# Will this change to a Trainium2 kernel pass its check?

The kernel runs 3 model parts in a row (switch, bloom560, glmedge) on the 8 cores of one Trainium2 chip. It is written with Tile and Bass and kept as a source tree under src/, which a build step joins into one file. The check builds it, runs it in the instruction-level simulator with the race detector on, and compares the outputs with a reference. The source before the change passes.

## The change

~~~diff
--- a/src/bloom560/attention.py
+++ b/src/bloom560/attention.py
@@ -4,6 +4,7 @@
     order = [(0, range(0, 4)), (1, range(0, 4)), (0, range(4, 8)), (1, range(7, 3, -1))]
     units = [(h, i, 128 * i + 128) for h, tiles in order for i in tiles]
     on_dve = (1, 3, 5, 7, 9, 13)
+    fill = range(10, 16)
     def __init__(self, k, projections):
         super().__init__(k)
         a, self.projections = k.a, projections
--- a/src/common/exchange.py
+++ b/src/common/exchange.py
@@ -66,7 +66,8 @@
         pieces = lambda rows: rows.rearrange("r j f -> r (j f)").rearrange("r (c e) -> c r e", e=2048)
         sync = self.k.nc.sync
         if len(self.parts) > 1:
-            sync.dma_start(out=rows[:, 1:, :, :], in_=every[:, 1:, :, :])
+            out, in_ = (x.rearrange("b r j f -> (r j) b f") for x in (rows[:, 1:, :, :], every[:, 1:, :, :]))
+            sync.dma_start(out=out, in_=in_)
             return
         for b in range(4):
             sync.dma_start(out=pieces(rows[b, 1:, :, :]), in_=pieces(every[b, 1:, :, :]))
--- a/src/common/softmax.py
+++ b/src/common/softmax.py
@@ -14,6 +14,7 @@
 class Units:
     key = values = s = p = pt = nat = negm = rec = back = None
     units = on_dve = ()
+    fill = ()
     def __init__(self, k):
         self.k, self.t, self.last = k, {}, len(self.units) - 1
     def wait(self, engine, *key):
@@ -32,6 +33,8 @@
         if u >= 2:
             self.wait(nc.tensor, "max", u - 2)
         out = k.a.bank(2 * (u % 2), 2)
+        if u in self.fill:
+            warm(k, 2 * (u % 2), 1)
         for x in range(0, n, 512):
             last = nc.tensor.matmul(out[:, x : min(n, x + 512)], self.q(head, tile), self.key[:, x : min(n, x + 512)], start=True, stop=True)
         self.t["score", u] = k.pe, k.pe(last)
--- a/src/switch/sections.py
+++ b/src/switch/sections.py
@@ -96,19 +96,20 @@
         masked = route.masks(k)
         outproj.begin(k)
         touch(k, pe="wo1", act="sent", dve="h1", bank=6, spare=5)
+        counted = route.count(k, masked)
         outproj.project_own(k, 0)
-        counted = route.count(k, masked)
+        route.sender(k, counted)
         outproj.project_own(k, 1)
-        route.sender(k, counted)
+        route.gated(k)
+        ready = route.receiver(k)
         outproj.select(k, outproj.project_shared(k))
         finished(k, k.act, "sent")
         finished(k, k.dve, "sent")
-        warm(k, 6, 4)
+        warm(k, 6, 2)
         rows = columns.turn_rest(k, a.bank(7)[:, 420:])
+        route.turn(k, ready)
+        columns.copy_rest(k, a.bank(7)[:, 420:], rows)
         warm(k, 6, 6)
-        route.gated(k)
-        route.turn(k, route.receiver(k))
-        columns.copy_rest(k, a.bank(7)[:, 420:], rows)
 def expert(k):
     nc, a = k.nc, k.a
     with section(
@@ -119,7 +120,6 @@
         pool="hid1 alibi2",
     ):
         touch(k, pe="compact", act="hc relu1", dve="hid1", spare=5)
-        warm(k, 6, 2)
         tail = k.pool(nc.gpsimd.memset(a.hid1[:, :, experts.SLOTS :], 0.0))
         rest(k, "sent")
         got_down = load.load_expert(k, "down")
@@ -131,5 +131,5 @@
         for _ in aside:
             pass
         experts.expand(k, hid, experts.down(k, hid, tail, got_down))
-        warm(k, 2, 8)
+        warm(k, 2, 4)
 
~~~

## Review

The diff reorders calls in a section of src/switch/sections.py: route.gated and route.receiver now run before outproj.select, route.sender before outproj.project_own(k, 1), and route.turn before the section's last warm. The question for these lines is which tiles, banks and pools that section declares and which engine waits it places around the moved calls.

~~~text
$ cat -n src/switch/sections.py | sed -n '60,136p'
60	        for i in range(4, 8):
61	            x.square(i)
62	        x.rstd(2)
63	        x.rstd(3)
64	        for i in range(4, 8):
65	            x.scale(i)
66	            if i % 2:
67	                x.turn(i // 2)
68	        k.dve.wait(nc.gpsimd, k.dve.n)
69	        ones = k.pool(nc.gpsimd.memset(a.v1[:, :, :, 64:65], 1.0))
70	        late = constants.build(k)
71	        k.pool.wait(nc.gpsimd, k.pool(nc.gpsimd.memset(a.got1a[:], 0.0)))
72	        k.pool.wait(nc.gpsimd, k.pool(nc.gpsimd.memset(a.wo1[64:128, 4:8, :], 0.0)))
73	        prepare.zero(k)
74	        keys = [qkv.keys(k, 0, first_k, on_act=True)]
75	        queries = qkv.queries(k, 0, first_q, on_act=True)
76	        for b in range(3):
77	            x.out(1, b)
78	        second_k = qkv.project(k, qkv.K, 1, x)
79	        k.pool.wait(nc.vector, first)
80	        own = qkv.own(k, 0, queries)
81	        keys.append(qkv.keys(k, 1, second_k, on_act=True))
82	        for ticket in got_b:
83	            nc.vector.wait_ge(*ticket)
84	        k.pool.wait(nc.tensor, got_w[qkv.V])
85	        attention.Attention(k, x, ones, {0: [*keys, (k.dve, own)]}, late).run()
86	def dispatch(k):
87	    a = k.a
88	    with section(
89	        k, "switch_dispatch",
90	        pe="ps ident selg compact xo got1a got1b wo1 sel h1 zeros below mown owner mine ones split blocks nrowb six eight sloperow",
91	        act="ps zeros junk_s rr h1",
92	        dve="ps gown mown rank sel pos16 selg gall mall sums mine owner split nrow nrowb cnt row16 val compact count comb expand h1 rr colv ba2 bx2",
93	    ):
94	        rest(k, "mix1b")
95	        bloom_load.load_qkv(k)
96	        masked = route.masks(k)
97	        outproj.begin(k)
98	        touch(k, pe="wo1", act="sent", dve="h1", bank=6, spare=5)
99	        outproj.project_own(k, 0)
100	        counted = route.count(k, masked)
101	        outproj.project_own(k, 1)
102	        route.sender(k, counted)
103	        outproj.select(k, outproj.project_shared(k))
104	        finished(k, k.act, "sent")
105	        finished(k, k.dve, "sent")
106	        warm(k, 6, 4)
107	        rows = columns.turn_rest(k, a.bank(7)[:, 420:])
108	        warm(k, 6, 6)
109	        route.gated(k)
110	        route.turn(k, route.receiver(k))
111	        columns.copy_rest(k, a.bank(7)[:, 420:], rows)
112	def expert(k):
113	    nc, a = k.nc, k.a
114	    with section(
115	        k, "switch_experts",
116	        pe="ps sent_in compact hc w_e_gate w_e_up hid1 w_e_down expand eo zeros",
117	        act="ps zeros colv hc relu1 eo back wraw2 wqkv2",
118	        dve="ps colv cnt ncmax flag hc relu1 hid1 eo back alibi2 wqkv2 wext2",
119	        pool="hid1 alibi2",
120	    ):
121	        touch(k, pe="compact", act="hc relu1", dve="hid1", spare=5)
122	        warm(k, 6, 2)
123	        tail = k.pool(nc.gpsimd.memset(a.hid1[:, :, experts.SLOTS :], 0.0))
124	        rest(k, "sent")
125	        got_down = load.load_expert(k, "down")
126	        bloom_load.load_out_projection(k)
127	        bloom_load.load_up(k, (0, 1))
128	        ready = experts.compaction(k)
129	        aside = chain(prepare.alongside(k), route.overflow(k))
130	        hid = experts.gate_up(k, ready, aside)
131	        for _ in aside:
132	            pass
133	        experts.expand(k, hid, experts.down(k, hid, tail, got_down))
134	        warm(k, 2, 8)
~~~

The section declares PE, ACT and DVE tiles; columns.turn_rest is handed bank 7 from column 420, and route.gated, receiver and turn stand after it in the old order. From the hunk names route.count, sender, gated, receiver and turn: which engines, banks and waits do these use?

~~~text
$ cat -n src/switch/route.py | sed -n '1,80p'
1	import concourse.bass as bass
2	from src.common.arena import BF
3	from src.common.kernel import ALU, AX, src
4	from src.switch.config import SLOTS, WINDOW
5	def load_gates(k):
6	    g, st, a = k.ins["switch_gates"], k.stream, k.a
7	    st.load(a.gall, a.gall[:], g[:, :].rearrange("(p i) c -> p i c", i=8))
8	    st.load(a.gown, a.gown[:], src(g, k.pid_sp * 256, (2048, 4), (8, 32), (1, 8)))
9	def masks(k):
10	    a, v, dve = k.a, k.nc.vector, k.dve
11	    v.tensor_scalar(a.mown[:], a.gown[:], 0.0, None, op0=ALU.not_equal)
12	    dve.wait(v, dve(v.tensor_scalar(a.mall[:], a.gall[:], 0.0, None, op0=ALU.not_equal)))
13	    dve.wait(v, dve(v.tensor_reduce(a.sums[:], a.mall[:].rearrange("p i c -> p c i"), axis=AX.X, op=ALU.add)))
14	    v.tensor_copy(a.mine[:, 0:1], a.sums[:, bass.ds(k.pid, 1)])
15	    return dve(v.tensor_tensor(a.split[:], a.owner[:, :, 0:8], a.sums[:].unsqueeze(1).broadcast_to([128, 8, 8]), op=ALU.mult))
16	def count(k, masked):
17	    nc, a, ps = k.nc, k.a, k.a.bank(7)
18	    k.dve.wait(nc.tensor, masked)
19	    nc.tensor.matmul(ps[:, 0:8], a.below[:], a.mown[:], start=True, stop=True)
20	    nc.tensor.matmul(ps[:, 16:17], a.owner[:].rearrange("p d j -> p (d j)"), a.mine[:, 0:1], start=True, stop=True)
21	    return k.pe(nc.tensor.matmul(ps[0:1, 64:128], a.ones[:, 0:1], a.split[:].rearrange("p r c -> p (r c)"), start=True, stop=True))
22	def sender(k, counted):
23	    nc, a, v, dve, pe, ps = k.nc, k.a, k.nc.vector, k.dve, k.pe, k.a.bank(7)
24	    pe.wait(v, counted)
25	    dve(v.tensor_copy(a.nrowb[:, 0:1], ps[:, 16:17]))
26	    v.tensor_copy(a.nrow[:, 0:1], ps[:, 16:17])
27	    v.tensor_copy(a.cnt[0:1, :], ps[0:1, 64:128])
28	    ranks = dve(v.scalar_tensor_tensor(a.rank[:], ps[:, 0:8], 1.0, a.mown[:], op0=ALU.add, op1=ALU.mult))
29	    dve.wait(nc.tensor, ranks)
30	    before = pe(nc.tensor.matmul(ps[:, 17:18], a.blocks[:], a.nrowb[:, 0:1], start=True, stop=True))
31	    dve.wait(v, ranks)
32	    dve.wait(v, dve(v.tensor_scalar(a.rank[:], a.rank[:], -1.0, None, op0=ALU.add)))
33	    wide = lambda x: x.unsqueeze(2).broadcast_to([128, 8, 16])
34	    for h in range(2):
35	        sel, pos = a.sel[:, h, :].rearrange("p (c j) -> p c j", c=8), a.pos16[:, h, :].unsqueeze(1).broadcast_to([128, 8, 16])
36	        last = v.tensor_tensor(sel, wide(a.rank[:]), pos, op=ALU.is_equal)
37	    dve(last)
38	    pe.wait(v, before)
39	    dve(v.tensor_copy(a.nrow[:, 1:2], ps[:, 17:18]))
40	def gated(k):
41	    a, v = k.a, k.nc.vector
42	    for h in range(2):
43	        sel, selg = (x[:, h, :].rearrange("p (c j) -> p c j", c=8) for x in (a.sel, a.selg))
44	        last = v.tensor_tensor(selg, sel, a.gown[:].unsqueeze(2).broadcast_to([128, 8, 16]), op=ALU.mult)
45	    return k.dve(last)
46	def receiver(k):
47	    a, v, dve = k.a, k.nc.vector, k.dve
48	    dve.wait(v, dve.n)
49	    v.tensor_scalar(a.val[:, 0, :], a.row16[:], a.nrow[:, 0:1], None, op0=ALU.is_lt)
50	    dve.wait(v, dve(v.tensor_scalar(a.val[:, 1, :], a.row16[:], a.nrow[:, 1:2], 1.0, op0=ALU.add, op1=ALU.add)))
51	    dve.wait(v, dve(v.tensor_tensor(a.val[:, 0, :], a.val[:, 0, :], a.val[:, 1, :], op=ALU.mult)))
52	    dve.wait(v, dve(v.tensor_scalar(a.val[:, 0, :], a.val[:, 0, :], -1.0, None, op0=ALU.add)))
53	    v.tensor_scalar(a.compact[:, 0, :], a.count[:], a.val[:, 0, 0:1], None, op0=ALU.is_equal)
54	    return dve(v.tensor_scalar(a.compact[:, 1, :], a.count[:], a.val[:, 0, 1:2], None, op0=ALU.is_equal))
55	def overflow(k):
56	    a, v, dve = k.a, k.nc.vector, k.dve
57	    one = lambda i: a.ncmax[0:1, i : i + 1]
58	    dve.wait(v, dve.n)
59	    v.tensor_reduce(one(9), a.cnt[0:1, :], axis=AX.X, op=ALU.max)
60	    dve.wait(v, dve(v.tensor_reduce(a.ncmax[0:1, 0:8], a.cnt[0:1, :].rearrange("p (r c) -> p c r", c=8), axis=AX.X, op=ALU.add)))
61	    dve.wait(v, dve(v.tensor_reduce(one(8), a.ncmax[0:1, 0:8], axis=AX.X, op=ALU.max)))
62	    dve.wait(v, dve(v.tensor_scalar(one(8), one(8), float(SLOTS), None, op0=ALU.is_gt)))
63	    dve.wait(v, dve(v.tensor_scalar(one(9), one(9), float(WINDOW), None, op0=ALU.is_gt)))
64	    dve.wait(v, dve(v.tensor_tensor(one(10), one(8), one(9), op=ALU.max)))
65	    dve(v.tensor_copy(a.flag[0:1, 0:1], one(10)))
66	    yield
67	def turn(k, ready):
68	    nc, a, v = k.nc, k.a, k.nc.vector
69	    bank = a.bank(7, dtype=BF)
70	    k.dve.wait(nc.tensor, ready)
71	    for h in range(2):
72	        nc.tensor.transpose(bank[:, 128 * h : 128 * h + 128], a.selg[:, h, :], a.ident[:])
73	        for s in range(2):
74	            last = nc.tensor.transpose(bank[:, 256 + 256 * s + 128 * h : 384 + 256 * s + 128 * h], a.compact[:, h, 128 * s : 128 * s + 128], a.ident[:])
75	    k.pe.wait(v, k.pe(last))
76	    v.tensor_copy(a.comb[:].rearrange("p h t -> p (h t)"), bank[:, 0:256])
77	    k.dve(v.tensor_copy(a.expand[:].rearrange("p s h t -> p (s h t)"), bank[:, 256:768]))
~~~

Counting, sender and turn share bank 7, and gated (lines 40 to 45) reads sel with no wait of its own, though sender writes sel at line 36. The diff puts only outproj.project_own(k, 1) between sender and gated, where select and columns.turn_rest, among others, stood before. What DVE waits do project_own and select of outproj place, and which tiles do they touch?

~~~text
$ cat -n src/switch/outproj.py | sed -n '1,75p'
1	from src.common.arena import BF
2	from src.common.kernel import ACTF, ALU
3	from src.common.norm import mean_square
4	from src.common.warm import warm
5	from src.switch.config import D, EPS
6	WIDE = ((0, 512), (512, 768))
7	def begin(k):
8	    for lo, hi in WIDE:
9	        k.nc.tensor.matmul(k.a.ps[:, lo:hi], k.a.ident[:], k.a.xo[:, lo:hi], start=True, stop=False)
10	def project_own(k, i):
11	    lo, hi = WIDE[i]
12	    for r in range(8):
13	        k.nc.tensor.matmul(k.a.ps[:, lo:hi], k.a.got1a[:, r, :], k.a.wo1[:, r, lo:hi], start=False, stop=r == 7)
14	def project_shared(k):
15	    nc, a = k.nc, k.a
16	    ticks = []
17	    for lo, hi in WIDE:
18	        for r in range(8):
19	            rows = slice(64 * (r % 2), 64 * (r % 2) + 64)
20	            last = nc.tensor.matmul(a.ps[rows, lo:hi], a.got1b[64:128, r, :], a.wo1[64:128, r // 2, lo:hi], start=False, stop=r >= 6, skip_group_check=True)
21	        ticks.append(k.pe(last))
22	    return ticks
23	def select(k, ticks):
24	    nc, a, pe, act, dve = k.nc, k.a, k.pe, k.act, k.dve
25	    v, s = nc.vector, nc.scalar
26	    for i, (lo, hi) in enumerate(WIDE):
27	        pe.wait(s, ticks[i])
28	        squared = act(mean_square(nc, s, a.junk_s[:, lo:hi], a.ps[:, lo:hi], D, a.rr[:, i : i + 1]))
29	        if i == 0:
30	            act.wait(v, squared)
31	            first = dve(v.tensor_scalar(a.rr[:, 0:1], a.rr[:, 0:1], EPS, None, op0=ALU.add))
32	    act.wait(s, squared)
33	    dve.wait(s, first)
34	    act.wait(s, act(s.activation(a.rr[:, 1:2], a.rr[:, 1:2], ACTF.Ln, bias=a.rr[:, 0:1])))
35	    rstd = act(s.activation(a.rr[:, 0:1], a.rr[:, 1:2], ACTF.Exp, scale=-0.5))
36	    warm(k, 6, 4)
37	    act.wait(v, rstd)
38	    act.wait(s, rstd)
39	    wide = dve(v.tensor_scalar_mul(a.h1[:, 0:512], a.ps[:, 0:512], a.rr[:, 0:1]))
40	    act.wait(nc.tensor, act(s.activation(a.h1[:, 512:D], a.ps[:, 512:D], ACTF.Copy, scale=a.rr[:, 0:1])))
41	    for lo, hi in WIDE[::-1]:
42	        if lo == 0:
43	            dve.wait(nc.tensor, wide)
44	        for h, eng, c, copy in ((1, v, dve, v.tensor_copy), (0, s, act, s.copy)):
45	            rows = a.ps[:, 1024 * (h + 1) + lo : 1024 * (h + 1) + hi]
46	            pe.wait(eng, pe(nc.tensor.matmul(rows, a.sel[:, h, :], a.h1[:, lo:hi], start=True, stop=True)))
47	            c(copy(a.sent[:, h, lo:hi], rows))
~~~

In project_own lines 10 to 13 hold PE matmuls without DVE waits; select waits on PE, ACT and DVE tickets before its sel matmuls (lines 27 to 46). Open: sel from sender line 36 to gated; bank 7 and bank 6; the fill warm; the merged exchange DMA. The call k.dve.wait appears in route.py (lines 18 and 70): where are the wait helper, warm, touch and finished defined?

~~~text
$ grep -rnE 'def (wait|warm|touch|finished|rest|turn_rest|copy_rest|section|bank|__call__)\(|detect_race|race_det' src
src/switch/front.py:15:    def wait(self, engine, *key):
src/common/warm.py:2:def warm(k, bank, n):
src/common/warm.py:6:def touch(k, pe="", act="", dve="", bank=7, spare=6):
src/common/arena.py:31:    def bank(self, b, n=1, dtype=F32):
src/common/stream.py:28:def rest(k, name):
src/common/order.py:6:    def __call__(self, ins, by=1):
src/common/order.py:10:    def wait(self, engine, tick):
src/common/order.py:16:def finished(k, counter, *names):
src/common/order.py:19:def section(k, name, **uses):
src/common/columns.py:29:def turn_rest(k, out):
src/common/columns.py:36:def copy_rest(k, out, tick):
src/common/softmax.py:19:    def wait(self, engine, *key):
~~~

The grep placed the ticket's __call__ and wait, finished and section in src/common/order.py. Does a ticket's wait become an explicit semaphore instruction on the engine, and does anything in that file add a wait between two instructions of one engine, such as sender line 36 and gated line 44?

~~~text
$ cat -n src/common/order.py | sed -n '1,60p'
1	from contextlib import contextmanager
2	class Counter:
3	    def __init__(self, tc, name, engine):
4	        self.sem, self.engine, self.n = tc.alloc_semaphore(name), engine, 0
5	        self.seen = {}
6	    def __call__(self, ins, by=1):
7	        ins.then_inc(self.sem, by)
8	        self.n += by
9	        return self.n
10	    def wait(self, engine, tick):
11	        if tick > self.seen.get(engine, 0):
12	            engine.wait_ge(self.sem, tick)
13	            self.seen[engine] = tick
14	    def reset(self):
15	        self.n, self.seen = 0, {}
16	def finished(k, counter, *names):
17	    k.early.setdefault((counter.sem, counter.n), []).extend(getattr(k.a, x)[:] for x in names)
18	@contextmanager
19	def section(k, name, **uses):
20	    counters = dict(pe=k.pe, act=k.act, dve=k.dve, pool=k.pool)
21	    for c in counters.values():
22	        c.reset()
23	    k.stream.reset()
24	    k.early, done = {}, {}
25	    with k.tc.tile_critical(name=name, done=done):
26	        yield
27	        for which, names in uses.items():
28	            c = counters[which]
29	            assert c.n, (name, which)
30	            done.setdefault((c.sem, c.n), []).extend(getattr(k.a, x)[:] for x in names.split())
31	        for key, tensors in (*k.early.items(), *k.stream.done.items()):
32	            done.setdefault(key, []).extend(tensors)
~~~

The ticket waits that route.py places by hand raise a question for the docs: what do they say about a later instruction of the same engine reading what an earlier one writes, and in which file?

~~~text
$ grep -rnE 'same engine|same-engine|in.order|pipelin|race' docs
(library or docs, not printed)
~~~

order.py line 12 shows a wait is an explicit wait_ge and the file adds none within an engine; the docs grep, a list cut at 40 of 190 lines, mainly from docs/SKILL.md and docs/trainium-docs/trace-analysis.md, gave no rule. SKILL.md names bass_interp.py for the simulator. Which lib lines say whether the race detector orders instructions of one engine, for sel of line 36 and gated line 44?

~~~text
$ grep -rnE '(race.*(same.engine|engine|pipeline|in.order|semaphore))|((same.engine|in.order|drain).*race)' lib/concourse
(library or docs, not printed)
~~~

The grep pointed to race_detector.py line 24 and bass_interp.py line 2868 in lib/concourse; those lines did not state the rule yet. Reading race_detector.py from its head: does the detector treat a write and a later read on one engine, without a semaphore wait, as ordered?

~~~text
$ cat -n lib/concourse/race_detector.py | sed -n '1,80p'
(library or docs, not printed)
~~~

Another changed place is Units in softmax.py with a fill warm in the score bank, and warm was listed in src/common/warm.py: what does warm write and read, and where is zeros placed?

~~~text
$ grep -rnE 'def warm|zeros|matmul\(k\.a\.bank|warm\(k|fill|self.wait\(|load_rows|\.parts|self\.t\["(score|max|exp|p|turn)' src
src/bloom560/sections.py:15:        pe="ps comb back_in ident z2 zeros vrows vquads wraw2 ba2 wext2 bx2",
src/bloom560/sections.py:16:        act="ps zeros y0b mv2 z2t",
src/bloom560/sections.py:20:        k.act.wait(k.nc.scalar, k.act(k.nc.scalar.activation(k.a.y0b[:, 767:768], k.a.zeros[:, 0:1], ACTF.Copy)))
src/bloom560/sections.py:21:        warm(k, 4, 2)
src/bloom560/sections.py:30:        pe="ps ident wqkv2 zall2_0 zall2_1 vt2 qa2 qb2 k2 p2 pt2 v2 nat2 zeros",
src/bloom560/sections.py:31:        act="ps zeros bias2 qa2 vt2 v2 s2 negm2 p2 pt2 mix2",
src/bloom560/sections.py:38:        warm(k, 3, 10)
src/bloom560/sections.py:48:        pe="ps zeros ones brow2 ident y0b got2 wo2 z3 hid2 wu2_0 wu2_1 wu2_2 wu2_3 wd2_0 wd2_1",
src/bloom560/sections.py:49:        act="ps zeros mv2 shift2 z3 colv hid2 cols",
src/bloom560/sections.py:56:        warm(k, 2, 4)
src/bloom560/sections.py:92:        pe="ps zeros ident hid2 pr_0 pr_1 wd2_0 wd2_1 wd2_2 wd2_3",
src/bloom560/sections.py:102:        warm(k, 3, 10)
src/bloom560/front.py:30:    warm(k, 4, 12)
src/bloom560/outproj.py:25:    warm(k, 3, 5)
src/bloom560/prepare.py:25:        last = g.affine_select(out=out, in_=out, pattern=[[-1, 1024]], compare_op=ALU.is_ge, fill=-BIG, base=896, channel_multiplier=1)
src/switch/experts.py:44:def down(k, hid, zeros, got):
src/switch/experts.py:46:    k.pool.wait(nc.tensor, zeros)
src/switch/sections.py:14:        pe="ps ident zeros six x1all h1t w_raw qa1 qb1 k1 p1 pt1 v1 nat1 flip",
src/switch/sections.py:23:        warm(k, 3, 12)
src/switch/sections.py:44:        warm(k, 3, 5)
src/switch/sections.py:90:        pe="ps ident selg compact xo got1a got1b wo1 sel h1 zeros below mown owner mine ones split blocks nrowb six eight sloperow",
src/switch/sections.py:91:        act="ps zeros junk_s rr h1",
src/switch/sections.py:106:        warm(k, 6, 4)
src/switch/sections.py:108:        warm(k, 6, 6)
src/switch/sections.py:116:        pe="ps sent_in compact hc w_e_gate w_e_up hid1 w_e_down expand eo zeros",
src/switch/sections.py:117:        act="ps zeros colv hc relu1 eo back wraw2 wqkv2",
src/switch/sections.py:122:        warm(k, 6, 2)
src/switch/sections.py:134:        warm(k, 2, 8)
src/switch/front.py:30:            self.wait(s, "square", i)
src/switch/front.py:35:        self.wait(v, "rstd", i // 2)
src/switch/front.py:40:            self.wait(nc.tensor, "scale", i)
src/switch/front.py:43:                self.wait(nc.tensor, "out", 0, c | 1)
src/switch/front.py:52:        self.wait(eng, "turned", n, b)
src/switch/outproj.py:36:    warm(k, 6, 4)
src/schedule.py:34:        parts = [(a.parts3_0[:], a.part3_0[:]), (a.parts3_1[:], a.part3_1[:])]
src/common/warm.py:2:def warm(k, bank, n):
src/common/warm.py:5:        k.nc.tensor.matmul(out, k.a.zeros[:, 0:128], k.a.zeros[:], start=True, stop=True)
src/common/warm.py:9:        nc.tensor.matmul(k.a.bank(bank)[0:1, 0:1], column(name), k.a.zeros[:, 0:1], start=True, stop=True)
src/common/warm.py:14:            last = eng.activation(cell, k.a.zeros[rows, 0:1], ACTF.Copy) if eng is nc.scalar else eng.memset(cell, 0.0)
src/common/constants.py:14:    ("zeros", [512], BF),
(76 lines in all)
~~~

race_detector.py is a Rust re-export, so its lines did not show the rule within one engine; warm (warm.py lines 2 to 5) is a matmul of zeros into the given bank, and zeros is in the PE list at bloom560/sections.py line 30. From the softmax hunk: does the fill warm write the score bank after its readers finished, and what does wait do?

~~~text
$ cat -n src/common/softmax.py | sed -n '1,76p'
1	from src.common.arena import BF
2	from src.common.kernel import ACTF, ALU
3	from src.common.warm import warm
4	COLUMNS = (slice(0, 65), slice(65, 130))
5	def spread(half, i, n, turned):
6	    if n == 4:
7	        return [(half.rearrange("p s (b j) -> p b s j", b=2), turned.rearrange("p (b s j) -> p b s j", b=2, s=8))]
8	    pairs, at = [], 0
9	    while n:
10	        m, b, s = 2 - i % 2 if n > 1 else 1, i // 2, 4 * (i % 2)
11	        pairs.append((half[:, s : s + 4 * m, 32 * b : 32 * b + 32], turned[:, at : at + 128 * m].rearrange("p (s j) -> p s j", j=32)))
12	        i, n, at = i + m, n - m, at + 128 * m
13	    return pairs
14	class Units:
15	    key = values = s = p = pt = nat = negm = rec = back = None
16	    units = on_dve = ()
17	    def __init__(self, k):
18	        self.k, self.t, self.last = k, {}, len(self.units) - 1
19	    def wait(self, engine, *key):
20	        counter, tick = self.t[key]
21	        counter.wait(engine, tick)
22	    def place(self, u):
23	        return self.units[u][1] % 4
24	    def mixed(self, u):
25	        return (6 + u // 4 % 2 if u < self.last else 7 - u // 4 % 2), self.place(u)
26	    def halves(self, u):
27	        n = self.units[u][2] // 128
28	        mid = (n + 1) // 2 if u == self.last else n
29	        return [(i, lo, hi, bank) for i, lo, hi, bank in ((0, 0, mid, 4 + u % 2), (1, mid, n, 0)) if lo < hi]
30	    def score(self, u):
31	        k, nc, (head, tile, n) = self.k, self.k.nc, self.units[u]
32	        if u >= 2:
33	            self.wait(nc.tensor, "max", u - 2)
34	        out = k.a.bank(2 * (u % 2), 2)
35	        for x in range(0, n, 512):
36	            last = nc.tensor.matmul(out[:, x : min(n, x + 512)], self.q(head, tile), self.key[:, x : min(n, x + 512)], start=True, stop=True)
37	        self.t["score", u] = k.pe, k.pe(last)
38	    def maximum(self, u):
39	        k, v, (head, tile, n) = self.k, self.k.nc.vector, self.units[u]
40	        self.wait(v, "score", u)
41	        if u >= 2:
42	            self.wait(v, "exp", u - 2, 0)
43	        self.t["max", u] = k.dve, k.dve(v.tensor_tensor_reduce(
44	            out=self.s[:, u % 2, 0:n], in0=k.a.bank(2 * (u % 2), 2)[:, 0:n], in1=self.bias(head, tile, n), scale=-1.0, scalar=3.0e38,
45	            op0=ALU.add, op1=ALU.min, accum_out=self.negm[:, u : u + 1],
46	        ))
47	    def exp(self, u):
48	        k, s = self.k, self.k.nc.scalar
49	        self.wait(s, "max", u)
50	        if u >= 2:
51	            self.wait(s, "turn", u - 2, 0)
52	        for i, lo, hi, _ in self.halves(u):
53	            x = slice(128 * lo, 128 * hi)
54	            self.t["exp", u, i] = k.act, k.act(s.activation(self.p[:, u % 2, x], self.s[:, u % 2, x], ACTF.Exp, bias=self.negm[:, u : u + 1], scale=-1.0))
55	    def turn(self, u, only=slice(None)):
56	        k, nc = self.k, self.k.nc
57	        for i, lo, hi, bank in self.halves(u)[only]:
58	            self.wait(nc.tensor, "exp", u, i)
59	            if u >= 2:
60	                self.wait(nc.tensor, *(("max", u - 1) if i else ("copy", u - 2, 0)))
61	            for j in range(lo, hi):
62	                last = nc.tensor.transpose(k.a.bank(bank, dtype=BF)[:, 128 * (j - lo) : 128 * (j - lo) + 128], self.weights(self.p[:, u % 2, :], j), k.a.ident[:])
63	            self.t["turn", u, i] = k.pe, k.pe(last)
64	    def copy(self, u):
65	        k, nc = self.k, self.k.nc
66	        on_dve = u in self.on_dve or u == self.last
67	        eng, c, copy = (nc.vector, k.dve, nc.vector.tensor_copy) if on_dve else (nc.scalar, k.act, nc.scalar.copy)
68	        for i, lo, hi, bank in self.halves(u):
69	            self.wait(eng, "turn", u, i)
70	            if u >= 2 and not i:
71	                self.wait(eng, "mix", u - 2)
72	            self.t["copy", u, i] = c, c(copy(self.pt[:, u % 2, 128 * lo : 128 * hi], k.a.bank(bank, dtype=BF)[:, 0 : 128 * (hi - lo)]))
73	    def mix(self, u):
74	        k, nc, (bank, place), taken = self.k, self.k.nc, self.mixed(u), COLUMNS[self.units[u][0]]
75	        if u % 4 == 0 and u >= 8:
76	            self.wait(nc.tensor, "sent", u - 8)
~~~

score's max wait (lines 32 to 33) precedes the fill warm, so the reader of that bank, maximum of u-2 (line 44), is done; unit widths of tiles 4 to 7 exceed 512, so line 36 rewrites the warm bytes. From the exchange hunk: what shapes have rows and every, and who waits on that DMA?

~~~text
$ cat -n src/common/exchange.py | sed -n '22,82p'
22	        n = len(first) + len(moves)
23	        swap_now(k, cc, first, cc.sems, moves)
24	        between()
25	        swap_now(k, cc, second, cc.sems[n:])
26	def swap_now(k, cc, pairs, sems, moves=()):
27	    for arm in k.tc.SwitchCoreId([mybir.EngineType.Pool], n=128):
28	        peer, back = (get_cc_xor_peer_info(x, 1, node_id_4=arm.node_id_4) for x in (arm.logical, arm.logical ^ 1))
29	        for (out, in_), sem in zip(pairs, sems):
30	            cc.remote_dma(out, in_, remote_sem=sem, pid=peer.peer_pid, routing_id=peer.peer_routing_id, dma_engine_mask=peer.peer_dma_mask)
31	        for (out, _), sem in zip(pairs, sems):
32	            cc.wait_inc(sem, back.peer_dma_mask.bit_count(), acquire=[out])
33	        move(cc, arm, moves, sems[len(pairs) :])
34	def on_rank0(k, work, *engines):
35	    for arm in k.tc.SwitchCoreId([mybir.EngineType.SP, *engines], n=128):
36	        if arm.logical % 8 == 0:
37	            work()
38	def send_to_rank0(k, cc, moves, sems):
39	    for arm in k.tc.SwitchCoreId([mybir.EngineType.Pool], n=128):
40	        move(cc, arm, moves, sems)
41	def move(cc, arm, moves, sems):
42	    rank = arm.logical % 8
43	    if rank:
44	        peer = get_cc_xor_peer_info(arm.logical, rank, node_id_4=arm.node_id_4)
45	        for (part, _, place), sem in zip(moves, sems):
46	            cc.remote_dma(place(rank), part, remote_sem=sem, pid=peer.peer_pid, routing_id=peer.peer_routing_id, dma_engine_mask=peer.peer_dma_mask)
47	    else:
48	        masks = [get_cc_xor_peer_info(arm.logical ^ r, r, node_id_4=arm.node_id_4).peer_dma_mask for r in range(1, 8)]
49	        for (_, every, _), sem in zip(moves, sems):
50	            cc.wait_inc(sem, sum(mask.bit_count() for mask in masks), acquire=[every])
51	class Rows:
52	    def __init__(self, k, tiles, out):
53	        rows, at, self.k, self.parts = out[:, :].rearrange("(b r j) f -> b r j f", b=4, r=8), 0, k, []
54	        for tile in tiles:
55	            n = tile.shape[1]
56	            self.parts.append((tile, k.nc.dram_tensor(f"{tile.name}_all", [4, 8, 32, n], BF), rows[:, :, :, at : at + n]))
57	            at += n
58	    def own(self):
59	        for tile, _, rows in self.parts:
60	            self.k.nc.sync.dma_start(out=rows[:, 0, :, :], in_=tile[:])
61	    def moves(self, i=0):
62	        tile, every, _ = self.parts[i]
63	        return [(tile[:], every[:, :, :, :], lambda rank: every[:, rank, :, :])]
64	    def store(self, i=0):
65	        _, every, rows = self.parts[i]
66	        pieces = lambda rows: rows.rearrange("r j f -> r (j f)").rearrange("r (c e) -> c r e", e=2048)
67	        sync = self.k.nc.sync
68	        if len(self.parts) > 1:
69	            sync.dma_start(out=rows[:, 1:, :, :], in_=every[:, 1:, :, :])
70	            return
71	        for b in range(4):
72	            sync.dma_start(out=pieces(rows[b, 1:, :, :]), in_=pieces(every[b, 1:, :, :]))
73	class Blocks:
74	    def __init__(self, k, tiles, out):
75	        self.k, self.tiles, self.out = k, tiles, out
76	    def own(self):
77	        for tile, _, cols in self.tiles:
78	            self.k.nc.scalar.dma_start(out=self.out[0:16, cols], in_=tile[0:16, :])
79	    def moves(self):
80	        place = lambda every: lambda rank: every[16 * rank : 16 * rank + 16, :]
81	        return [(tile[0:16, :], every[:, :], place(every)) for tile, every, _ in self.tiles]
82	    def store(self):
~~~

Lines 53 to 56 and 69 show both sides of the DMA with the axes b, r, j, f, so the diff's rearrange permutes source and target alike; the waiter on it was not shown. One open point is the engine rule, which the detector's re-exports do not state: what do the docs say of same-engine accesses, as with sel in sender line 36 and gated line 44?

~~~text
$ grep -rnE '([Ss]ame[ -]engine|own engine|one engine).*(\brac(e|es|y)\b|RAW|hazard|semaphore|wait|pipeline|overlap|in order)' docs
(library or docs, not printed)
~~~

On the engine question, 01-bass.md line 203 says waits within one engine are often needed. gated has no such wait in the new order. Open, undecided by read lines: columns.turn_rest internals and the waiter of the merged DMA. Does the check report a race on sel?

## Verdict

1. The change moves route.gated and route.receiver ahead of outproj.select, changes warm counts, adds fill warms and merges axes of a DMA.
2. sel: sender writes it on DVE (route.py 36) and increments at 37; gated reads it on DVE (44) with no wait. Formerly select stood between: its PE matmul reads sel (outproj.py 46) after PE waited for later DVE or ACT tickets (39 to 43), and DVE waited on that matmul. That carried the order.
3. Now project_own(k, 1) (outproj.py 10 to 13) and sender's tail remain between. The pe.wait at route.py 38 is for the matmul of line 30, which waited only for ranks, issued before sel. Line 37's ticket is not waited for before 44; receiver's dve.wait (48) comes after. order.py 10 to 13 adds no implicit wait, and the docs say that waits within one engine are often needed. This likely fires.
4. Fill warm: score waits for max u-2 first (softmax.py 32 to 33), then rewrites the 512 columns; closed.
5. compact and bank 7: turn waits for ready (route.py 70), a later ticket than sender's reads; closed. Columns above 420 lie beyond turn's 768 BF columns, that is 384 F32.
6. DMA: source and target are permuted alike (exchange.py 53 to 56, 69), so values stay; its waiter was not seen and stays open with less weight.
7. The sel race weighs most: data race.

Forecast: data race.

## The check

~~~text
tile_stack_switch_bloom560_glmedge.py: 40 modules, 1842 lines
E   concourse.bass_interp.WorkerRaceCondition: Worker process crashed during simulation: 1 (exit code 1), 2 (exit code 1), 3 (exit code 1), 4 (exit code 1), 5 (exit code 1), 6 (exit code 1), 7 (exit code 1)
E   Worker 1 raised bass_rust.RaceCondition: Single-core race (core 0)
E   READ(timed_kernel/sel_132) without proper synchronization with prior op WRITE(timed_kernel/sel_132) which is DVE instruction #86, but this READ is only synchronized with DVE instructions through #85.
E   Prior Instruction I-1131 : DVE TensorTensor wait:S[dve]>=63 out=[dt.bfloat16@timed_kernel/sel_132_set:[[256, 128], [1, 128]]] in=[dt.float32@timed_kernel/rank_163_set:[[8, 128], [1, 8], [0, 16]], dt.float32@timed_kernel/pos16_152_set:[[32, 128], [0, 8], [1, 16]]] op=AluOpType.is_equal  layer=timed_kernel
E   Current Instruction I-1143 : DVE TensorTensor out=[dt.bfloat16@timed_kernel/selg_168_set:[[256, 128], [1, 128]]] in=[dt.bfloat16@timed_kernel/sel_132_set:[[256, 128], [1, 128]], dt.bfloat16@timed_kernel/gown_155_set:[[8, 128], [1, 8], [0, 16]]] op=AluOpType.mult  layer=timed_kernel
E   Prior WRITE AP: PhysicalAccessPattern(ap=[[256, 128], [1, 128]], offset=0, dtype=dt.bfloat16, dynamic_ap_info=None, memref='timed_kernel/sel_132', memsetref='timed_kernel/sel_132_set', shape_register=None, bass_ap=None)
E   Current READ AP: PhysicalAccessPattern(ap=[[256, 128], [1, 128]], offset=0, dtype=dt.bfloat16, dynamic_ap_info=None, memref='timed_kernel/sel_132', memsetref='timed_kernel/sel_132_set', shape_register=None, bass_ap=None)
E   Shadow view of prior WRITE:478
E   Shadow view of current READ:478
E   Prior Instruction Traceback:
E     File "test_sim_stack_switch_bloom560_glmedge.py", line 1161, in test_tile_stack_switch_bloom560_glmedge
E       _rtest()
E     File "test_sim_stack_switch_bloom560_glmedge.py", line 867, in test_tile_stack_switch_bloom560_glmedge
E       _ret = tile_stack_switch_bloom560_glmedge_kernel(tc, ins, outs)
E     File "src/main.py:32, in tile_stack_switch_bloom560_glmedge_kernel
E       schedule__run(k)
E     File "src/schedule.py:15, in schedule__run
E       switch_sections__dispatch(k)
E     File "src/switch/sections.py:101, in switch_sections__dispatch
E       switch_route__sender(k, counted)
E     File "src/switch/route.py:36, in switch_route__sender
E       last = v.tensor_tensor(sel, wide(a.rank[:]), pos, op=common_kernel__ALU.is_equal)
E   Current Instruction Traceback:
E     File "test_sim_stack_switch_bloom560_glmedge.py", line 1161, in test_tile_stack_switch_bloom560_glmedge
E       _rtest()
E     File "test_sim_stack_switch_bloom560_glmedge.py", line 867, in test_tile_stack_switch_bloom560_glmedge
E       _ret = tile_stack_switch_bloom560_glmedge_kernel(tc, ins, outs)
E     File "src/main.py:32, in tile_stack_switch_bloom560_glmedge_kernel
E       schedule__run(k)
E     File "src/schedule.py:15, in schedule__run
E       switch_sections__dispatch(k)
E     File "src/switch/sections.py:103, in switch_sections__dispatch
E       switch_route__gated(k)
E     File "src/switch/route.py:44, in switch_route__gated
E       last = v.tensor_tensor(selg, sel, a.gown[:].unsqueeze(2).broadcast_to([128, 8, 16]), op=common_kernel__ALU.mult)
E   caused by RuntimeError: in instruction I-1143: OpDebugInfo(OpDebugInfoData { op_name: None, tensorizer_id: None, filename: Some("tile_stack_switch_bloom560_glmedge.py"), lineno: Some(1514), bass_funcname: Some("switch_route__gated"), kernel_name: Some("test_tile_stack_switch_bloom560_glmedge:timed_kernel"), 
E   (The other workers' errors are in this exception's `raised`, and on stderr.)
1 failed
~~~

## Finding the cause

The run shows gated's read of sel at route.py line 44 reaching the detector unordered with DVE instruction #86, the write at line 36, while synchronized through #85. Left from the forecast: columns.turn_rest and copy_rest, whose place among the moved calls changed. Which tiles and ticket waits do their lines in src/common/columns.py hold?

~~~text
$ cat -n src/common/columns.py | sed -n '1,50p'
1	from src.common.arena import BF
2	from src.common.stream import bunch
3	SIXES, EIGHTS = ("bloom560_g_a", "bloom560_b_a", "switch_g_m", "switch_g_a"), ("bloom560_g_m", "bloom560_b_m", "glmedge_g_m", "glmedge_g_m")
4	EXT, EIGHT, SLOPE = 24, 36, 68
5	QUADS, ROWS = "bloom560_b_up", ("bloom560_b_q", "bloom560_b_k", "bloom560_b_v")
6	AT = {QUADS: 0} | {name: 16 + i for i, name in enumerate(ROWS)}
7	NT = 16 + len(ROWS)
8	def load_sixes(k):
9	    vec = {name: k.ins[name][:] for name in SIXES}
10	    return bunch(k, [(k.a.six, k.a.six[i : i + 1, 0 : vec[name].shape[0]], vec[name].unsqueeze(0)) for i, name in enumerate(SIXES)])
11	def load_rest(k):
12	    a, st, ins = k.a, k.stream, k.ins
13	    for i, name in enumerate(EIGHTS[:2]):
14	        st.load(a.eight, a.eight[i : i + 1, :], ins[name][:].unsqueeze(0))
15	    st.load(a.eight, a.eight[2:4, :], ins["glmedge_g_m"][:].rearrange("(h f) -> h f", h=2))
16	    st.load(a.sloperow, a.sloperow[0:1, :], ins["bloom560_slope"][:].unsqueeze(0))
17	    for i, name in enumerate(ROWS):
18	        st.load(a.vrows, a.vrows[i : i + 1, :], ins[name][:].unsqueeze(0))
19	    st.load(a.vquads, a.vquads[0:4, :], ins[QUADS][:].rearrange("(c f) -> c f", c=4))
20	def put(k, out, at, rows, x, m=128):
21	    return k.nc.tensor.matmul(out[0:m, at : at + rows], x, k.a.ident[0:rows, 0:rows], start=True, stop=True)
22	def turn_sixes(k, out):
23	    for i in range(6):
24	        last = put(k, out, 4 * i, 4, k.a.six[0:4, i:768:6])
25	    return k.pe(last)
26	def copy_sixes(k, out, tick):
27	    k.pe.wait(k.nc.vector, tick)
28	    return k.dve(k.nc.vector.tensor_copy(k.a.colv[:, 0:EXT], out[:, 0:EXT]))
29	def turn_rest(k, out):
30	    a = k.a
31	    for i in range(6):
32	        put(k, out, EXT + 2 * i, 2, a.six[0:2, 768 + i : 768 + i + 6 * 42 + 1 : 6], 43)
33	    for i in range(8):
34	        put(k, out, EIGHT + 4 * i, 4, a.eight[0:4, i::8])
35	    return k.pe(k.nc.tensor.matmul(out[:, SLOPE : SLOPE + 2], a.ones[0:1, :], a.sloperow[0:1, :], start=True, stop=True))
36	def copy_rest(k, out, tick):
37	    a, v = k.a, k.nc.vector
38	    k.pe.wait(v, tick)
39	    v.tensor_copy(a.colv[0:43, EXT:EIGHT], out[0:43, EXT:EIGHT])
40	    v.tensor_copy(a.bx2[0:43, :], out[0:43, EXT + 1 : EIGHT : 2])
41	    v.tensor_copy(a.ba2[:], a.colv[:, 1:EXT:4])
42	    return k.dve(v.tensor_copy(a.colv[:, EIGHT:], out[:, EIGHT : SLOPE + 2]))
43	def six(a, name, i):
44	    at = 4 * i + SIXES.index(name)
45	    return a.colv[:, at : at + 1]
46	def ext(a, name, i):
47	    at = EXT + 2 * i + SIXES.index(name)
48	    return a.colv[0:43, at : at + 1]
49	def eight(a, name, i, half=0):
50	    at = EIGHT + 4 * i + EIGHTS.index(name) + half
~~~

columns.py lines 20 to 42 answer that turn_rest and copy_rest touch six, eight, sloperow, ones, ident, colv, bx2, ba2 and bank columns 420 plus 24 to 420 plus 69, and copy_rest waits on the PE ticket; nothing there touches sel. The named cause is the missing DVE wait in gated. Does one wait there, on the current DVE count, clear the race?

The message names sel: the DVE write at route.py line 36 (instruction #86) and the DVE read at line 44 in gated, synchronized only through #85. The change moved route.gated in src/switch/sections.py ahead of outproj.select. In the old order select's last copy on DVE first waited for a PE matmul that reads sel (outproj.py line 46), and PE had already waited for a DVE ticket issued after sel (line 43), so DVE held proof that sel was written. Between the two accesses now stand the PE matmuls of project_own(k, 1) and the end of sender, whose pe.wait at line 38 is for the matmul of line 30; that matmul waited for ranks alone, which precedes sel. The ticket of line 37 is waited for by nothing before line 44.

~~~diff
--- a/src/switch/route.py
+++ b/src/switch/route.py
@@ -39,6 +39,7 @@
     dve(v.tensor_copy(a.nrow[:, 1:2], ps[:, 17:18]))
 def gated(k):
     a, v = k.a, k.nc.vector
+    k.dve.wait(v, k.dve.n)
     for h in range(2):
         sel, selg = (x[:, h, :].rearrange("p (c j) -> p c j", c=8) for x in (a.sel, a.selg))
         last = v.tensor_tensor(selg, sel, a.gown[:].unsqueeze(2).broadcast_to([128, 8, 16]), op=ALU.mult)
~~~

The race on sel should be gone, since DVE now waits for its own count after line 39, which includes the sel ticket of line 37. The check likely passes; the merged DMA is the part whose waiter was not read.

~~~text
tile_stack_switch_bloom560_glmedge.py: 40 modules, 1843 lines
Relative error of output 0 in the simulator: 4.141e-03
Relative error of output 1 in the simulator: 6.897e-03
Relative error of output 2 in the simulator: 8.034e-03
1 passed
~~~

## Why

The change moved route.gated in src/switch/sections.py ahead of outproj.select. Sender writes sel on DVE (src/switch/route.py line 36) and gated reads it on DVE (line 44). In the old order select lay between: ACT waited for the DVE ticket first, issued after sel (src/switch/outproj.py line 33), and DVE then waited for ACT's rstd (line 37). In the new order DVE's last wait before gated, at route.py line 38, covers a matmul that waited for ranks, issued before sel. The RaceCondition named DVE write #86 of sel, with the read synchronized only through #85. With k.dve.wait(v, k.dve.n) added to gated and nothing else changed, the check passed.

In these versions gated's DVE read of sel raced when no DVE wait before it covered sender's write, and held when one did, through select's tickets or on the DVE count.

Read before the verdict: src/switch/sections.py:60-136, src/switch/route.py:1-80, src/switch/outproj.py:1-75, src/common/order.py:1-60, lib/concourse/race_detector.py:1-80, src/common/softmax.py:1-76, src/common/exchange.py:22-82.
